# Will this change to a Trainium2 kernel pass its check?

The kernel runs 3 model parts in a row (bitnet, griffin, tinyllama) on the 8 cores of one Trainium2 chip. It is written with Tile and Bass and kept as a source tree under src/, which a build step joins into one file. The check builds it, runs it in the instruction-level simulator with the race detector on, and compares the outputs with a reference. The source before the change passes.

## The change

~~~diff
--- a/src/schedule.py
+++ b/src/schedule.py
@@ -55,12 +55,12 @@
     *second, rotate_second = qkv.queries(k, 1)
     weave.add(second)
     weave.rest()
-    norm_in.residual(k)
     weave.add(qkv.queries(k, 2))
     qkv.pick(k)
     weave.fill(2)
     qkv.turn_keys(k)
     rotate_second()
+    norm_in.residual(k)
     k.cols.turn("rows1", "b_s")
     attend.run(k, weave)
     k.cols.turn("rows", "b_s")
~~~

## Review

The change moves norm_in.residual(k) in src/schedule.py from before the third query projection to after rotate_second(). What does the whole schedule around that call look like, and which calls lie between the old and the new place?

~~~text
$ cat -n src/schedule.py | sed -n '1,80p'
1	from src.bitnet import attend, down, load, norm_in, out, qkv, up
2	from src.common import consts
3	from src.common.dims import ACT
4	from src.common.weave import Weave
5	from src.griffin import down as g_down
6	from src.griffin import enter, gates, proj, rates
7	from src.griffin import load as g_load
8	from src.griffin import out as g_out
9	from src.griffin import up as g_up
10	from src.tinyllama import attend as t_attend
11	from src.tinyllama import cache, tables
12	from src.tinyllama import enter as t_enter
13	from src.tinyllama import load as t_load
14	from src.tinyllama import out as t_out
15	from src.tinyllama import qkv as t_qkv
16	def start(k):
17	    nc, stream = k.nc, k.stream
18	    for engine in (nc.vector, nc.scalar):
19	        k.read_index(engine)
20	    nc.scalar.preload_act_table(ACT.Exp)
21	    consts.make(nc, k.ar)
22	    load.clear(k)
23	    load.gains_in(k)
24	    stream.run("b_x0", "b_x1", "b_x2r")
25	    stream.run("b_rope", queue="small")
26	    k.read_index(nc.sync, nc.gpsimd)
27	    consts.warm(nc, k.ar, "warm7", 30)
28	    stream.run("b_wkv", "b_wq", "b_wqx", "b_xown", "b_xownb", "b_xext")
29	    load.gains(k)
30	    stream.run("b_wo")
31	    attend.masks(k)
32	def later_columns(k):
33	    g_load.columns(k)
34	    t_load.columns(k)
35	    k.cols.load("rows", k.nc.sync)
36	def tables_of_all(k):
37	    rates.columns(k)
38	    proj.zero_pad(k)
39	    proj.tap_matrices(k)
40	    tables.rotation(k)
41	    tables.masks(k)
42	    tables.zero_queries(k)
43	def bitnet(k):
44	    start(k)
45	    k.cols.turn("rows0", "warm7")
46	    norm_in.stats(k)
47	    norm_in.turn_x(k)
48	    norm_in.rstd(k)
49	    qkv.kv(k)
50	    later_columns(k)
51	    k.stream.run("b_wox", "b_wgu0", "b_wgu1", after="kv")
52	    norm_in.rope_tables(k)
53	    weave = Weave()
54	    weave.add(qkv.queries(k, 0))
55	    *second, rotate_second = qkv.queries(k, 1)
56	    weave.add(second)
57	    weave.rest()
58	    norm_in.residual(k)
59	    weave.add(qkv.queries(k, 2))
60	    qkv.pick(k)
61	    weave.fill(2)
62	    qkv.turn_keys(k)
63	    rotate_second()
64	    k.cols.turn("rows1", "b_s")
65	    attend.run(k, weave)
66	    k.cols.turn("rows", "b_s")
67	    k.stream.fine = True
68	    k.stream.run("b_wgu2", after="mix")
69	    consts.warm(k.nc, k.ar, "warm7", 8)
70	    out.run(k)
71	    k.stream.run("b_wd", "b_wdt", "b_wdx", "b_wdtx", after="x2_1")
72	    up.pack_tails(k)
73	    consts.warm(k.nc, k.ar, "warm4", 6)
74	    up.run(k)
75	    k.stream.run("g_wu", "g_wy", "g_wr", "g_wi", "g_wo", after="hid_2")
76	    tables_of_all(k)
77	    down.run(k, enter.ready)
78	    k.nc.scalar.preload_act_table(ACT.Gelu_apprx_tanh)
79	def griffin(k):
80	    for h in range(2):
~~~

The schedule showed that queries(k, 2), qkv.pick, weave.fill(2), turn_keys and rotate_second come between the old and new place, and it imports norm_in from src.bitnet. Which tiles does residual read and write?

~~~text
$ cat -n src/bitnet/norm_in.py | sed -n '1,80p'
1	from src.bitnet.config import CHUNKS, D, EPS, SCALE, T
2	from src.common.dims import ACT, ALU, BF, P, blocks
3	from src.common.matmul import Turns
4	from src.common.norms import columns_to_rows, rsqrt_mean
5	from src.common.pipeline import Pipeline, scale_rows
6	def x_rows(k, b):
7	    return k.ar.sb(("b_x0", "b_x1", "b_x2r")[b])
8	def turn_x(k):
9	    nc, ar = k.nc, k.ar
10	    xT, ident = ar.sb("b_xT"), ar.sb("ident")
11	    def work(c, ps):
12	        for b, (a, m) in enumerate(blocks(T)):
13	            last = nc.tensor.matmul(ps[:, a : a + m], x_rows(k, b)[:, c * P : c * P + P], ident[:m, :m], start=True, stop=True)
14	        return last
15	    def leave(engine, c, ps):
16	        return scale_rows(nc, engine, xT[:, c, :], ps[:], k.cols.col("b_ga", c), ACT.Copy)
17	    ps = [ar.bank("b_x", i, (P, T), k.f32) for i in range(4)]
18	    tiles = [xT, ident, ar.sb("cols"), *(x_rows(k, b) for b in range(3))]
19	    Pipeline(k, "x").run(CHUNKS, ps, work, leave, lambda c: c > 4 and c % 2 == 1, tiles)
20	def stats(k):
21	    st, junk = k.ar.sb("b_stat"), k.ar.sb("b_junk")
22	    for b, (_, m) in enumerate(blocks(T)):
23	        k.nc.scalar.activation(junk[:m, b, :], x_rows(k, b)[:], ACT.Square, accum_out=st[:m, b : b + 1])
24	def rstd(k):
25	    st = k.ar.sb("b_stat")
26	    rsqrt_mean(k.nc, k.ar, st[:, 3:6], st[:, 0:3], T, D, EPS)
27	def rope_tables(k):
28	    nc, ar = k.nc, k.ar
29	    rows = ar.bank("b_stat", 0, (P, T), k.f32)
30	    columns_to_rows(nc, ar, rows, ar.sb("b_stat")[:, 3:6], T)
31	    rstd = ar.sb("b_rstd")
32	    nc.vector.tensor_scalar(rstd[:], rows[:], SCALE, None, ALU.mult)
33	    for i, name in enumerate(("b_cosq", "b_sinq")):
34	        ps = ar.bank("b_tables", i, (P, T), BF)
35	        for h in range(2):
36	            for b, (a, m) in enumerate(blocks(T)):
37	                nc.tensor.transpose(ps[64 * h : 64 * h + 64, a : a + m], ar.sb("b_rope")[:m, i, b, :], ar.sb("ident")[:m, :m])
38	        nc.vector.tensor_tensor(ar.sb(name)[:], ps[:], rstd[:], ALU.mult)
39	    nc.vector.tensor_scalar(ar.sb("b_sinq")[64:], ar.sb("b_sinq")[64:], -1.0, None, ALU.mult)
40	def residual(k):
41	    nc, ar = k.nc, k.ar
42	    turns = Turns(nc, ar, "b_tables")
43	    out = ar.sb("b_xres")
44	    for j in range(2):
45	        ps = turns.bank((P, T))
46	        for b, (a, m) in enumerate(blocks(T)):
47	            rows = ar.sb("b_xown")[:, b, :] if b < 2 else ar.sb("b_xownb")[:]
48	            turns.turn(ps[:, a : a + m], rows[:, j * P : (j + 1) * P])
49	        turns.leave(out[:, j * T : (j + 1) * T], ps[:])
50	    ps = turns.bank((P, 160))
51	    for b in range(2):
52	        turns.turn(ps[:, 80 * b : 80 * b + 80], ar.sb("b_xext")[:, b, :])
53	    turns.leave(out[:, 2 * T :], ps[:])
~~~

The qkv calls in between are in src/bitnet/qkv.py. Which tiles do queries, pick, turn_keys and rotate_second allocate and read, and on which engines?

~~~text
$ cat -n src/bitnet/qkv.py | sed -n '1,80p'
1	from concourse import bass
2	from src.bitnet.blocks import mine
3	from src.bitnet.config import CHUNKS, KV_OWN, T
4	from src.common.dims import ALU, BF, P, blocks
5	from src.common.matmul import Sum, accumulate
6	def kv(k):
7	    nc, ar = k.nc, k.ar
8	    w, own = ar.sb("b_wkv"), ar.sb("b_kvrow")
9	    for b, (a, m) in enumerate(blocks(T)):
10	        ps = ar.bank("b_kv", b, (P, 2 * KV_OWN), k.f32)
11	        accumulate(nc, ps[:m], [(ar.sb("b_xT")[:, c, a : a + m], w[:, c].rearrange("p s n -> p (s n)")) for c in range(CHUNKS)])
12	        nc.vector.tensor_scalar(own[:m, b, :], ps[:m], ar.sb("b_stat")[:m, 3 + b : 4 + b], None, ALU.mult)
13	    k.marks["kv"] = k.ex.gather(k.ex.view("ex_b", 6 * KV_OWN), own[:].rearrange("p b n -> p (b n)"))
14	def pick(k):
15	    nc, ar = k.nc, k.ar
16	    got = k.ex.view("ex_b", 6 * KV_OWN).rearrange("p r (b s n) -> p b r s n", b=3, s=2)
17	    for s, (row, name, engine) in enumerate((("b_kall", "b_krow", nc.vector), ("b_vall", "b_v", nc.scalar))):
18	        every, t = ar.sb(row), ar.sb(name)
19	        copy = nc.scalar.copy if s else nc.vector.tensor_copy
20	        for b in range(3):
21	            copy(every[:, b].rearrange("p (r n) -> p r n", r=8), got[:, b, :, s, :])
22	        copy(t[:, :, 0, :], every[:, :, bass.ds(k.core(engine).pair * P, P)])
23	        copy(t[:, :, 1, :], every[:, :, 512:640])
24	def turn_keys(k):
25	    nc, ar = k.nc, k.ar
26	    row, out, tmp = (ar.sb(n) for n in ("b_krow", "b_krot", "b_ktmp"))
27	    lo, hi = row[:, :, :, :64], row[:, :, :, 64:]
28	    cos, sin = (ar.sb("b_rope")[:, i].unsqueeze(2).broadcast_to([P, 3, 2, 64]) for i in range(2))
29	    nc.vector.tensor_tensor(tmp[:, 0], hi, sin, ALU.mult)
30	    nc.vector.tensor_tensor(tmp[:, 1], lo, cos, ALU.mult)
31	    nc.vector.tensor_tensor(out[:, :, :, :64], tmp[:, 1], tmp[:, 0], ALU.subtract)
32	    nc.vector.tensor_tensor(tmp[:, 2], lo, sin, ALU.mult)
33	    nc.vector.tensor_tensor(tmp[:, 3], hi, cos, ALU.mult)
34	    nc.vector.tensor_tensor(out[:, :, :, 64:], tmp[:, 3], tmp[:, 2], ALU.add)
35	    for g in range(2):
36	        ps = ar.bank("b_turn", g, (P, T), BF)
37	        for b, (a, m) in enumerate(blocks(T)):
38	            nc.tensor.transpose(ps[:, a : a + m], out[:m, b, g, :], ar.sb("ident")[:m, :m])
39	        nc.scalar.copy(ar.sb("b_kT")[:, g, :], ps[:])
40	def rotate(k, engine, out, q, cos, sin):
41	    a, b = k.ar.next("b_turn"), k.ar.next("b_turn")
42	    engine.tensor_tensor(a[:], q[:], cos[:], ALU.mult)
43	    engine.tensor_tensor(b[:64], q[64:], sin[64:], ALU.mult)
44	    engine.tensor_tensor(b[64:], q[:64], sin[:64], ALU.mult)
45	    engine.tensor_tensor(out, a[:], b[:], ALU.add)
46	def queries(k, j):
47	    nc, ar = k.nc, k.ar
48	    ps = ar.bank("b_q", j, (P, T), k.f32)
49	    s = Sum(nc, ps[:], CHUNKS)
50	    w = ar.sb("b_wqx") if j == 2 else ar.sb("b_wq")[:, :, j * P : j * P + P]
51	    def piece(c):
52	        def go():
53	            s.add([(w[:, i, :], ar.sb("b_xT")[:, i, :]) for i in range(c, c + 4)])
54	        return go
55	    def leave():
56	        out = ar.sb("b_qT")[:, j, :]
57	        if j < 2:
58	            rotate(k, nc.vector, out, ps, ar.sb("b_cosq"), ar.sb("b_sinq"))
59	            return
60	        nc.scalar.copy(ar.sb("b_q2")[:], ps[:])
61	        rotate(k, nc.gpsimd, out, ar.sb("b_q2"), ar.sb("b_cosq"), ar.sb("b_sinq"))
62	        nc.gpsimd.tensor_copy(ar.sb("b_qx")[:], mine(k, out, nc.gpsimd))
63	    return [piece(c) for c in range(0, CHUNKS, 4)] + [lambda: None] * (j == 2) + [leave]
~~~

residual turns b_xown, b_xownb and b_xext through banks named b_tables into b_xres, while qkv.py uses banks b_q, b_turn and the SBUF tiles b_kall, b_krow, b_ktmp. Hazards opened: two banks sharing PSUM, SBUF bytes of b_xres or its sources reused, and a queue order that blocks. Where are these names placed?

~~~text
$ grep -rnE 'b_xres|b_xown|b_xext|b_tables|b_turn|"b_q"|b_xownb' src
src/schedule.py:28:    stream.run("b_wkv", "b_wq", "b_wqx", "b_xown", "b_xownb", "b_xext")
src/bitnet/norm_in.py:34:        ps = ar.bank("b_tables", i, (P, T), BF)
src/bitnet/norm_in.py:42:    turns = Turns(nc, ar, "b_tables")
src/bitnet/norm_in.py:43:    out = ar.sb("b_xres")
src/bitnet/norm_in.py:47:            rows = ar.sb("b_xown")[:, b, :] if b < 2 else ar.sb("b_xownb")[:]
src/bitnet/norm_in.py:52:        turns.turn(ps[:, 80 * b : 80 * b + 80], ar.sb("b_xext")[:, b, :])
src/bitnet/plan.py:14:    Item("b_xown", (P, 2, 256), BF, LOAD, B_Q),
src/bitnet/plan.py:15:    Item("b_xownb", (64, 256), BF, LOAD, B_Q),
src/bitnet/plan.py:16:    Item("b_xext", (80, 2, P), BF, LOAD, B_Q),
src/bitnet/plan.py:18:    Item("b_xres", (P, OWN), F32, B_IN, B_OUT),
src/bitnet/plan.py:24:    Item("b_turn", (P, T), F32, B_Q, B_ATTN, 4),
src/bitnet/plan.py:67:    "b_x": (0, 1, 2, 3), "b_stat": (4,), "b_tables": (5, 6), "b_kv": (6, 5, 0), "b_q": (6, 7, 5),
src/bitnet/plan.py:68:    "b_s": (0, 1), "b_turn": (2, 3), "b_mix": (4,),
src/bitnet/attend.py:40:        self.pT, ps = ar.next("b_pT"), ar.bank("b_turn", self.n, (P, 3, P), BF)
src/bitnet/load.py:44:    "b_xown": lambda k, t: [(t[:], k.ins["bitnet_x"][:256, own(k)].rearrange("(b p) n -> p b n", p=P))],
src/bitnet/load.py:45:    "b_xownb": lambda k, t: [(t[:], k.ins["bitnet_x"][256:T, own(k)])], "b_xext": x_extra,
src/bitnet/qkv.py:36:        ps = ar.bank("b_turn", g, (P, T), BF)
src/bitnet/qkv.py:41:    a, b = k.ar.next("b_turn"), k.ar.next("b_turn")
src/bitnet/qkv.py:48:    ps = ar.bank("b_q", j, (P, T), k.f32)
src/bitnet/out.py:10:    x2, x2g, sq, res = (parts(ar.sb(n)) for n in ("b_x2", "b_x2g", "b_sq", "b_xres"))
~~~

The reading of residual showed a class Turns from src/common/matmul.py that gives the banks and copies. Where are Turns, bank, next and sb defined in src/?

~~~text
$ grep -rnE 'class |def (bank|next|sb|turn|leave|fill|rest|add|_)' src/common
src/common/rank0.py:7:def _places():
src/common/rank0.py:9:def _mask(a, b):
src/common/rank0.py:11:class RowSink:
src/common/rank0.py:12:    def __init__(self, k, name, shape):
src/common/kit.py:7:class Core:
src/common/kit.py:8:    def __init__(self, value):
src/common/kit.py:14:class Kit:
src/common/kit.py:15:    def __init__(self, tc, stack, ins, outs, arena, loads):
src/common/arena.py:8:class Item:
src/common/arena.py:33:class Arena:
src/common/arena.py:34:    def __init__(self, tc, stack, items, banks):
src/common/arena.py:41:    def _tile(self, it, copy):
src/common/arena.py:45:    def sb(self, name):
src/common/arena.py:49:    def next(self, name):
src/common/arena.py:54:    def bank(self, name, i, shape, dtype):
src/common/stream.py:15:class Stream:
src/common/stream.py:16:    def __init__(self, k, loads):
src/common/stream.py:24:    def _load(self, item, after, queue):
src/common/order.py:2:def _inst(x):
src/common/weave.py:1:class Weave:
src/common/weave.py:2:    def __init__(self):
src/common/weave.py:4:    def add(self, pieces):
src/common/weave.py:6:    def fill(self, n=1):
src/common/weave.py:10:    def rest(self):
src/common/consts.py:32:class Columns:
src/common/consts.py:33:    def __init__(self, nc, ar):
src/common/consts.py:36:    def _take(self, name, n):
src/common/consts.py:40:    def add(self, name, rows):
src/common/consts.py:51:    def turn(self, rows, bank):
src/common/matmul.py:2:class Sum:
src/common/matmul.py:3:    def __init__(self, nc, out, n):
src/common/matmul.py:5:    def add(self, pairs):
src/common/matmul.py:13:class Turns:
src/common/matmul.py:14:    def __init__(self, nc, ar, banks, first=0):
src/common/matmul.py:16:    def bank(self, shape):
src/common/matmul.py:19:    def turn(self, out, block):
src/common/matmul.py:22:    def leave(self, out, ps, scale=None):
src/common/exchange.py:8:class Exchange:
src/common/exchange.py:9:    def __init__(self, tc, stack, arena):
src/common/pipeline.py:2:class Pipeline:
(43 lines in all)
~~~

src/bitnet/plan.py line 67 places b_tables in banks 5 and 6 and b_q in 6, 7 and 5, so queries(k, 2) and residual's first bank both take PSUM bank 5. Does Arena.bank release an earlier tile of the same bank?

~~~text
$ cat -n src/common/arena.py | sed -n '1,80p'
1	from dataclasses import dataclass
2	from src.common.dims import row_bytes
3	SBUF_BYTES = 206 * 1024
4	BANK_BYTES = 2048
5	BANKS = 8
6	ALIGN = 64
7	@dataclass(frozen=True)
8	class Item:
9	    name: str
10	    shape: tuple
11	    dtype: object
12	    first: int
13	    last: int
14	    copies: int = 1
15	    def one(self):
16	        return -(-row_bytes(self.shape, self.dtype) // ALIGN) * ALIGN
17	    def bytes(self):
18	        return self.one() * self.copies
19	def pack(items):
20	    placed, offsets = [], {}
21	    for it in sorted(items, key=lambda i: (-i.bytes(), i.first, i.name)):
22	        live = sorted((o, o + n) for o, n, a, b in placed if a <= it.last and it.first <= b)
23	        at = 0
24	        for lo, hi in live:
25	            if lo - at >= it.bytes():
26	                break
27	            at = max(at, hi)
28	        assert at + it.bytes() <= SBUF_BYTES, f"arena: no room for {it.name} at {at}, {it.bytes()} bytes"
29	        assert it.name not in offsets, f"arena: {it.name} is listed twice"
30	        offsets[it.name] = at
31	        placed.append((at, it.bytes(), it.first, it.last))
32	    return offsets
33	class Arena:
34	    def __init__(self, tc, stack, items, banks):
35	        self.items = {it.name: it for it in items}
36	        self.offsets = pack(items)
37	        self.pool = stack.enter_context(tc.sbuf_pool(name="arena", bufs=1))
38	        self.banks = stack.enter_context(tc.psum_pool(name="banks", bufs=1))
39	        self.plan = banks
40	        self.tiles, self.turn, self.made = {}, {}, 0
41	    def _tile(self, it, copy):
42	        self.made += 1
43	        tag = f"{it.name}_{self.made}"
44	        return self.pool.tile(list(it.shape), it.dtype, name=tag, tag=tag, offset=self.offsets[it.name] + copy * it.one())
45	    def sb(self, name):
46	        if name not in self.tiles:
47	            self.tiles[name] = self._tile(self.items[name], 0)
48	        return self.tiles[name]
49	    def next(self, name):
50	        it = self.items[name]
51	        n = self.turn.get(name, 0)
52	        self.turn[name] = n + 1
53	        return self._tile(it, n % it.copies)
54	    def bank(self, name, i, shape, dtype):
55	        k = self.plan[name][i % len(self.plan[name])]
56	        assert k * BANK_BYTES + row_bytes(shape, dtype) <= BANKS * BANK_BYTES, shape
57	        self.made += 1
58	        tag = f"bank{k}_{self.made}"
59	        return self.banks.tile(list(shape), dtype, name=tag, tag=tag, offset=k * BANK_BYTES)
~~~

The grep gave src/common/matmul.py lines 2 to 22 for Sum and Turns. Which start and stop flags does Sum set, which bank does Turns take first, and which engine copies in leave?

~~~text
$ cat -n src/common/matmul.py | sed -n '1,60p'
1	from src.common.dims import ACT, ALU, BF
2	class Sum:
3	    def __init__(self, nc, out, n):
4	        self.nc, self.out, self.n, self.done = nc, out, n, 0
5	    def add(self, pairs):
6	        for lhsT, rhs in pairs:
7	            self.nc.tensor.matmul(self.out, lhsT, rhs, start=self.done == 0, stop=self.done == self.n - 1)
8	            self.done += 1
9	        assert self.done <= self.n
10	        return self
11	def accumulate(nc, out, pairs):
12	    Sum(nc, out, len(pairs)).add(pairs)
13	class Turns:
14	    def __init__(self, nc, ar, banks, first=0):
15	        self.nc, self.ar, self.banks, self.n = nc, ar, banks, first - 1
16	    def bank(self, shape):
17	        self.n += 1
18	        return self.ar.bank(self.banks, self.n, shape, BF)
19	    def turn(self, out, block):
20	        m = block.shape[0]
21	        self.nc.tensor.transpose(out, block, self.ar.sb("ident")[:m, :m])
22	    def leave(self, out, ps, scale=None):
23	        if self.n % 2:
24	            if scale is None:
25	                self.nc.scalar.copy(out, ps)
26	            else:
27	                self.nc.scalar.activation(out, ps, ACT.Copy, scale=scale)
28	        elif scale is None:
29	            self.nc.vector.tensor_copy(out, ps)
30	        else:
31	            self.nc.vector.tensor_scalar(out, ps, scale, None, ALU.mult)
~~~

The grep gave src/common/weave.py for fill, rest and add. How many pieces does fill(2) run at the moment when residual now starts, and which pieces of queries(k, 2) are left over?

~~~text
$ cat -n src/common/weave.py | sed -n '1,30p'
1	class Weave:
2	    def __init__(self):
3	        self.todo = []
4	    def add(self, pieces):
5	        self.todo += pieces
6	    def fill(self, n=1):
7	        for piece in self.todo[:n]:
8	            piece()
9	        self.todo = self.todo[n:]
10	    def rest(self):
11	        self.fill(len(self.todo))
12	def in_steps(steps, n):
13	    for t in range(n + len(steps) - 1):
14	        for s, step in enumerate(steps):
15	            if 0 <= t - s < n:
16	                step(t - s)
~~~

Arena.bank makes a fresh pool tile at a fixed offset and frees nothing itself; fill(2) runs eight of the Sum's products, and residual takes bank 5 by Turns index 0. The scheduler's answer for an old tile used after a new one took its bytes decides between deadlock, bad read and wrong values. Which pages of docs/ speak of releasing or overlapping tiles?

~~~text
$ grep -rnE 'release|overlap|deadlock' docs
(library or docs, not printed)
~~~

The number of pieces in queries(k, 2) depends on CHUNKS. What are D, CHUNKS, T and OWN in the configuration?

~~~text
$ grep -rnE 'CHUNKS =|^D\b|^T\b|OWN =|^D, |P =|T =' src
src/main.py:18:EIGHT = ("core_a", "core_b", "hbm")
src/griffin/config.py:1:T, D = 256, 2048
src/griffin/config.py:3:CHUNKS = D // 128
src/griffin/config.py:4:OWN = 2 * T
src/griffin/config.py:9:FF_OWN = 512
src/common/stages.py:1:LOAD, B_IN, B_KV, B_Q, B_ATTN, B_OUT, B_UP, B_DOWN, G_PROJ, G_GATE, G_OUT, G_UP, G_DOWN, T_QKV, T_ATTN, T_OUT = range(16)
src/common/stages.py:2:LAST = T_OUT
src/common/dims.py:4:P = 128
src/common/dims.py:7:ACT = mybir.ActivationFunctionType
src/common/stream.py:4:LIMIT = 128 * 1024
src/tinyllama/config.py:2:CHUNKS = D // 128
src/tinyllama/config.py:11:FIRST = 256 - B
src/tinyllama/out.py:5:MIX_AT, OUT_AT = 5120, 6144
src/bitnet/config.py:1:T, D = 320, 2560
src/bitnet/config.py:2:CHUNKS = D // 128
src/bitnet/config.py:4:HALF_T = T // 2
src/bitnet/config.py:7:OWN = 2 * T + HALF_T
src/bitnet/config.py:8:KV_OWN = 80
src/bitnet/config.py:10:FF_OWN = FF // 8
~~~

CHUNKS is 2560/128 = 20, so queries(k, 2) has five product pieces, and fill(2) runs eight of twenty products before residual; the sum in bank 5 is still open when residual takes bank 5. The search in docs/ pointed to docs/trainium-docs/programming-models/02-tile.md line 48, on tiles placed by hand. What does it say of an old tile used after a new one was written?

~~~text
$ cat -n docs/trainium-docs/programming-models/02-tile.md | sed -n '28,90p'
(library or docs, not printed)
~~~

The page says the first write of a hand-placed tile waits for the last use of tiles written earlier on its bytes; residual's transpose would so wait for the scalar copy to b_q2 in weave pieces that come later. Does the rest of src/schedule.py fix program order by manual_schedule, and which calls stand inside that region, bitnet(k) among them?

~~~text
$ cat -n src/schedule.py | sed -n '79,130p'
79	def griffin(k):
80	    for h in range(2):
81	        proj.run(k, h)
82	    k.nc.scalar.preload_act_table(ACT.Exp)
83	    k.stream.run("g_wg", "g_wm", after="u_1")
84	    for h in range(2):
85	        gates.run(k, h)
86	    k.stream.run("g_wd", after="g_1")
87	    for h in range(2):
88	        g_out.run(k, h)
89	    k.stream.run("t_wk1", "t_wv", "t_wq", "t_k", "t_v", after="x2b_1")
90	    down.rows(k)
91	    down.send(k)
92	    for h in range(2):
93	        g_up.run(k, h)
94	        g_down.project(k, h)
95	    t_load.double_keys(k)
96	    g_down.collect(k, 0, lambda k, j: None)
97	    g_down.rows(k, 0)
98	    cache.turn_keys(k)
99	    g_down.collect(k, 1, t_enter.ready)
100	    k.stream.run("t_wo", after="y1")
101	    k.sinks[0].store(k.outs[0])
102	    k.nc.scalar.preload_act_table(ACT.Exp)
103	def tinyllama(k):
104	    t_enter.mine(k)
105	    g_down.rows(k, 1)
106	    g_down.send(k)
107	    t_qkv.run(k)
108	    k.sinks[1].store(k.outs[1])
109	    t_attend.run(k)
110	    t_out.send_mix(k)
111	    t_out.project(k)
112	    t_out.finish(k)
113	def run(k):
114	    with k.tc.manual_schedule():
115	        bitnet(k)
116	        griffin(k)
117	        tinyllama(k)
~~~

manual_schedule() at line 114 of src/schedule.py lists no engines and encloses bitnet(k). Which limits does docs/trainium-docs/programming-models/02-tile.md set on a written order with tiles sharing bytes?

~~~text
$ cat -n docs/trainium-docs/programming-models/02-tile.md | sed -n '182,212p'
(library or docs, not printed)
~~~

How last use is computed was not seen; the rule rests on the page read earlier, lines 48 and 206. Does the check stop at the wait of residual's first transpose for bank 5?

## Verdict

1. The change writes residual after queries(k, 2) and fill(2), not before (src/schedule.py 58 to 64).
2. PSUM: plan.py line 67 gives b_tables (5, 6) and b_q (6, 7, 5). queries(k, 2) takes bank 5 and residual's Turns starts at index 0, also bank 5 (matmul.py 15 to 18).
3. Before, residual finished with bank 5 before the sum of queries(k, 2) began.
4. Now rest() has emptied the weave, so fill(2) writes 2 x 4 = 8 of the 20 products. The other 12 and the copy to b_q2 (qkv.py 60) stay in the weave that goes to attend.run (schedule.py line 65), after residual.
5. 02-tile.md line 48: a hand-placed tile's first write waits for the last use of the tile written earlier on its bytes. residual's first transpose on PE so waits for the Activation copy to b_q2, which needs the 12 products on PE.
6. schedule.py line 114, manual_schedule() without engines, keeps PE in written order: the products stand behind the transpose. This is a cycle; line 206 of the page names "Deadlock detected!" for such an order.
7. residual's second bank is 6, whose b_q tile of j = 0 was finished by rest(): closed. The sources b_xown, b_xownb, b_xext live until B_Q and b_xres until B_OUT (plan.py 14 to 18); real offsets were not computed, so this stays open but weighs little.
8. Open: the Rust code for last use was not seen. Deadlock weighs most.

Forecast: deadlock.

## The check

~~~text
tile_stack_bitnet_griffin_tinyllama.py: 45 modules, 1673 lines
E   concourse.bass_interp.DeadlockException: Deadlock detected!
E   Tile bank5_69_610 (needed by I-611, InstMatmult from src/common/matmul.py:21) is waiting for a slot of tag 'bank5_69' (without tag= or offset=, a tile's tag is its name) of pool 'banks' (bufs=1); live tiles on the bytes of that tag's free slots: bank5_56_561.
E   If tiles on the same bytes must be live at the same time, give one of them other bytes, for example with offset= or a larger ring window.
Core 0 deadlocked waiting for tile slot bank5_69_610 (space=PSUM, bytes=262144, tag=Some("bank5_69_banks_98")) in I-611
(cores stuck: [0]; every core's waits and its program are in check.log)
1 failed
~~~

## Finding the cause

The check confirmed the deadlock on bank 5: the transpose at src/common/matmul.py line 21 waits for bank5_56_561. Banks 6 and 7 held b_q of j = 0 and j = 1, both read before residual. Which other code names banks, and is b_res a free name?

~~~text
$ grep -rnE 'BANKS|b_res|ar\.bank\(|Turns\(|bank[0-9]_' src
src/main.py:3:from src.bitnet.plan import BANKS as b_banks
src/main.py:6:from src.common.consts import BANKS as WARM
src/main.py:12:from src.griffin.plan import BANKS as g_banks
src/main.py:16:from src.tinyllama.plan import BANKS as t_banks
src/griffin/down.py:11:        ps = ar.bank(f"g_down{h}", n, (P, 4, TH), k.f32)
src/griffin/down.py:22:        ps = ar.bank("g_sum", 2 * h + j, (P, TH), k.f32)
src/griffin/down.py:29:    ps = Turns(k.nc, ar, "g_rows").bank((P, 2 * P))
src/griffin/proj.py:11:        ps = k.ar.bank(banks, first + i, (P, TH), k.f32)
src/griffin/proj.py:19:    ps = [ar.bank(f"g_proj{h}", i, (P, TH), k.f32) for i in range(4)]
src/griffin/proj.py:51:    ps = ar.bank("g_conv", h, (P, 2, TH), k.f32)
src/griffin/plan.py:39:BANKS = {
src/common/arena.py:5:BANKS = 8
src/common/arena.py:56:        assert k * BANK_BYTES + row_bytes(shape, dtype) <= BANKS * BANK_BYTES, shape
src/common/consts.py:5:BANKS = {"warm0": (0,), "warm4": (4,), "warm7": (7,)}
src/common/consts.py:20:    ps = ps or ar.bank(bank, 0, (P, 512), F32)
src/common/consts.py:53:        ps = self.ar.bank(bank, 0, (P, P), BF)
src/common/matmul.py:18:        return self.ar.bank(self.banks, self.n, shape, BF)
src/common/norms.py:18:    ps = ar.bank(bank, 0, tuple(out.shape), F32)
src/common/norms.py:24:    ps = ar.bank(bank, 0, (P, 4), F32)
src/common/norms.py:28:    rows = ar.bank(bank, 0, (P, n), F32)
src/tinyllama/plan.py:41:BANKS = {
src/tinyllama/cache.py:6:    turns = Turns(k.nc, ar, "t_cache")
src/tinyllama/attend.py:8:    s = ar.bank("t_s", rb, (P, KEYS), k.f32)
src/tinyllama/attend.py:24:    turns = Turns(nc, ar, "t_turn", rb)
src/tinyllama/attend.py:35:    ps = ar.bank("t_mix", rb, (P, 4, E), k.f32)
src/tinyllama/attend.py:59:    ps = ar.bank("t_turn", 0, (E, 192), BF)
src/tinyllama/qkv.py:8:    q, new, v = ar.bank("t_qkv", 0, (P, 4, NB), k.f32), ar.bank("t_qkv", 2, (P, NB), k.f32), ar.bank("t_qkv", 3, (NB, E), k.f32)
src/tinyllama/qkv.py:23:    turned = ar.bank("t_qkv", 1, (P, 2, 4, PAIRS), k.f32)
src/tinyllama/qkv.py:37:    turned = ar.bank("t_qkv", 2, (P, NB), k.f32)
src/tinyllama/out.py:14:        ps = ar.bank("t_out", j, (P, B), k.f32)
src/tinyllama/out.py:23:        ps = ar.bank("t_out", 2 + h, (B, D // 2), BF)
src/bitnet/down.py:9:    ps = [ar.bank("b_down", j, (P, T if j < 2 else HALF_T), k.f32) for j in range(3)]
src/bitnet/down.py:27:    turns = Turns(nc, ar, "b_rows")
src/bitnet/norm_in.py:17:    ps = [ar.bank("b_x", i, (P, T), k.f32) for i in range(4)]
src/bitnet/norm_in.py:29:    rows = ar.bank("b_stat", 0, (P, T), k.f32)
src/bitnet/norm_in.py:34:        ps = ar.bank("b_tables", i, (P, T), BF)
src/bitnet/norm_in.py:42:    turns = Turns(nc, ar, "b_tables")
src/bitnet/plan.py:66:BANKS = {
src/bitnet/up.py:30:        ps = [ar.bank("b_up", 2 * j + i, (P, T), k.f32) for i in range(2)]
src/bitnet/up.py:43:    ps = ar.bank("b_tail", 0, (P, T), k.f32)
(48 lines in all)
~~~

Does check.log show the instructions that wait behind I-611 on PE?

~~~text
$ grep -rnE 'bank5_56|I-611|bank5_69' check.log
2:Core 0, ins I-612, InstMatmult from src/common/matmul.py:21 deadlocked waiting for instruction I-611, InstMatmult from src/common/matmul.py:21 to start in instruction I-612
4:Core 0, ins I-613, InstMatmult from src/common/matmul.py:21 deadlocked waiting for instruction I-611, InstMatmult from src/common/matmul.py:21 to start in instruction I-613
7:Core 0, ins I-614, InstTensorCopy from src/common/matmul.py:29 deadlocked waiting for instruction I-611, InstMatmult from src/common/matmul.py:21 to complete in instruction I-614
16:Core 0, ins I-621, InstMatmult from src/common/matmul.py:21 deadlocked waiting for instruction I-611, InstMatmult from src/common/matmul.py:21 to start in instruction I-621
11563:Core 0, ins I-4103, BassTilePoolBoundary (release boundary of pool banks) from src/main.py:32 deadlocked waiting for instruction I-611, InstMatmult from src/common/matmul.py:21 to complete in instruction I-4103
13543:Core 0, ins I-4104, BassTilePoolBoundary (release boundary of pool arena) from src/main.py:32 deadlocked waiting for instruction I-611, InstMatmult from src/common/matmul.py:21 to complete in instruction I-4104
16973:Core 0, ins I-4444, BassTileRelease from test_sim_stack_bitnet_griffin_tinyllama.py::865 deadlocked waiting for instruction I-611, InstMatmult from src/common/matmul.py:21 to complete in instruction I-4444
17078:Core 0, ins I-4456, BassTileRelease from test_sim_stack_bitnet_griffin_tinyllama.py::865 deadlocked waiting for instruction I-611, InstMatmult from src/common/matmul.py:21 to complete in instruction I-4456
17350:Core 0, ins I-4503, BassTileRelease from test_sim_stack_bitnet_griffin_tinyllama.py::865 deadlocked waiting for instruction I-611, InstMatmult from src/common/matmul.py:21 to complete in instruction I-4503
20820:Core 0 deadlocked waiting for tile slot bank5_69_610 (space=PSUM, bytes=262144, tag=Some("bank5_69_banks_98")) in instruction I-611
23517:E   Tile bank5_69_610 (needed by I-611, InstMatmult from src/common/matmul.py:21) is waiting for a slot of tag 'bank5_69' (without tag= or offset=, a tile's tag is its name) of pool 'banks' (bufs=1); live tiles on the bytes of that tag's free slots: bank5_56_561.
~~~

The bank of k.cols.turn("rows1", "b_s") after residual is named in the plan as 0 and 1. Does the Columns code in src/common/consts.py take any of banks 5, 6 or 7?

~~~text
$ cat -n src/common/consts.py | sed -n '20,70p'
20	    ps = ps or ar.bank(bank, 0, (P, 512), F32)
21	    for _ in range(n):
22	        nc.tensor.matmul(ps[:, :width], ar.sb("ones")[:, :P], ar.sb("ones")[:, :width], start=True, stop=True)
23	    return ps
24	def make(nc, ar):
25	    for name in ("ones", "ones32"):
26	        nc.gpsimd.memset(ar.sb(name)[:], 1.0)
27	    nc.gpsimd.memset(ar.sb("expo")[:], -0.5)
28	    nc.gpsimd.affine_select(ar.sb("ident32")[:], ar.sb("ones32")[:], [[-1, P]], ALU.is_equal, 0.0, base=0, channel_multiplier=1)
29	    nc.vector.tensor_copy(ar.sb("ident")[:], ar.sb("ident32")[:])
30	    nc.gpsimd.memset(ar.sb("tri")[:], 0.0)
31	    nc.gpsimd.affine_select(ar.sb("tri")[:], ar.sb("tri")[:], [[-1, P]], ALU.is_ge, MASKED, base=0, channel_multiplier=1)
32	class Columns:
33	    def __init__(self, nc, ar):
34	        self.nc, self.ar = nc, ar
35	        self.at, self.n, self.first, self.pieces, self.groups = {}, 0, 0, [], {}
36	    def _take(self, name, n):
37	        self.at.setdefault(name, []).extend(range(self.n, self.n + n))
38	        self.n += n
39	        return slice(self.n - n - self.first, self.n - self.first)
40	    def add(self, name, rows):
41	        self.pieces.append((self._take(name, rows.shape[0]), rows))
42	    def repeat(self, name, row, times):
43	        self.pieces.append((self._take(name, 1), row.unsqueeze(1).broadcast_to([1, times, row.shape[1]])))
44	    def load(self, rows, engine):
45	        t = self.ar.sb(rows)
46	        for at, src in self.pieces:
47	            dst = t[at, :] if len(src.shape) == 2 else t[at, :].rearrange("r (i n) -> r i n", i=src.shape[1])
48	            engine.dma_start(out=dst, in_=src)
49	        self.groups[rows] = (self.first, self.n - self.first)
50	        self.first, self.pieces = self.n, []
51	    def turn(self, rows, bank):
52	        a, n = self.groups[rows]
53	        ps = self.ar.bank(bank, 0, (P, P), BF)
54	        self.nc.tensor.transpose(ps[:, :n], self.ar.sb(rows)[:n, :], self.ar.sb("ident")[:n, :n])
55	        self.nc.vector.tensor_copy(self.ar.sb("cols")[:, a : a + n], ps[:, :n])
56	    def col(self, name, i=0):
57	        c = self.at[name][i]
58	        return self.ar.sb("cols")[:, c : c + 1]
59	    def span(self, name, i, n):
60	        c = self.at[name][i]
61	        return self.ar.sb("cols")[:, c : c + n]
~~~

The log shows I-611, a transpose of b_xown, waiting for bank 5 held by bank5_56_561; the 48-line bank list showed b_res in none of its 40 printed lines. consts.py line 53 takes the bank it is given, b_s here, so bank 0. Does residual run with banks 6 and 7?

The message names bank5_69, needed by I-611, the transpose at src/common/matmul.py line 21 that reads b_xown, while bank5_56_561 is live on the same bytes. src/bitnet/plan.py line 67 gives bank 5 both to b_tables index 0 and to b_q index 2. fill(2) has written 8 of the 20 products of queries(k, 2), so its sum is still open. The 12 others and the copy at src/bitnet/qkv.py line 60 come from weave.fill() at src/bitnet/attend.py line 76. manual_schedule() at src/schedule.py line 114 keeps those products behind I-611 on PE, and I-611 waits for the release that only they make possible. The change set this off by placing norm_in.residual(k) after rotate_second().

~~~diff
--- a/src/bitnet/norm_in.py
+++ b/src/bitnet/norm_in.py
@@ -39,7 +39,7 @@
     nc.vector.tensor_scalar(ar.sb("b_sinq")[64:], ar.sb("b_sinq")[64:], -1.0, None, ALU.mult)
 def residual(k):
     nc, ar = k.nc, k.ar
-    turns = Turns(nc, ar, "b_tables")
+    turns = Turns(nc, ar, "b_res")
     out = ar.sb("b_xres")
     for j in range(2):
         ps = turns.bank((P, T))
--- a/src/bitnet/plan.py
+++ b/src/bitnet/plan.py
@@ -65,7 +65,7 @@
 ]
 BANKS = {
     "b_x": (0, 1, 2, 3), "b_stat": (4,), "b_tables": (5, 6), "b_kv": (6, 5, 0), "b_q": (6, 7, 5),
-    "b_s": (0, 1), "b_turn": (2, 3), "b_mix": (4,),
+    "b_s": (0, 1), "b_turn": (2, 3), "b_mix": (4,), "b_res": (6, 7),
     "b_out": (6, 7, 5), "b_up": (0, 1, 2, 3), "b_tail": (5,), "b_down": (6, 7, 4), "b_rows": (4, 5),
 }
 
~~~

The build likely schedules the kernel and the check likely passes: bank 6 was read by rest() and bank 7 by rotate_second(), both written before residual, so its transposes wait on earlier instructions, and the sum in bank 5 stays whole. The late call stays in its new place.

~~~text
tile_stack_bitnet_griffin_tinyllama.py: 45 modules, 1673 lines
Relative error of output 0 in the simulator: 5.188e-03
Relative error of output 1 in the simulator: 6.729e-03
Relative error of output 2 in the simulator: 6.807e-03
1 passed
~~~

The fix was run again with one part left out at a time (lines of the changed kernel):
- src/bitnet/norm_in.py:42: needed; without it: E   concourse.bass_interp.DeadlockException: Deadlock detected!
- src/bitnet/plan.py:68: needed; without it: E   KeyError: 'b_res'

## Why

In src/bitnet/plan.py, bank 5 serves both b_tables index 0 and b_q index 2. The change placed norm_in.residual(k) after fill(2), when 8 of the 20 products of queries(k, 2) were written; the other 12 and the copy to b_q2 stay in the weave passed to attend.run. Under manual_schedule() in src/schedule.py, those products stand behind residual's first transpose on PE. The build stopped with "Deadlock detected!": I-611 waited for bank5_69 while bank5_56_561 was live. With residual on banks 6 and 7 and its call still in the new place, the check passed; with norm_in.py line 42 put back, the deadlock returned. In these runs, residual deadlocked when written between the first and last products of queries(k, 2) on the same bank, and passed when written before them or on other banks.

Read before the verdict: src/schedule.py:1-80, src/bitnet/norm_in.py:1-80, src/bitnet/qkv.py:1-80, src/common/arena.py:1-80, src/common/matmul.py:1-60, src/common/weave.py:1-30, docs/trainium-docs/programming-models/02-tile.md:28-90, src/schedule.py:79-130, docs/trainium-docs/programming-models/02-tile.md:182-212.
